# Will this change to a Trainium2 kernel pass its check?

The kernel runs 3 model parts in a row (w2v, aftf, olmo1) on the 8 cores of one Trainium2 chip. It is written with Tile and Bass and kept as a source tree under src/, which a build step joins into one file. The check builds it, runs it in the instruction-level simulator with the race detector on, and compares the outputs with a reference. The source before the change passes.

## The change

~~~diff
--- a/src/common/arena.py
+++ b/src/common/arena.py
@@ -47,6 +47,11 @@
     def turns(self, n, shape, dtype, name):
         places = [self._take(shape, dtype) for _ in range(n)]
         return Turns(lambda i: self.arena.sbuf.tile(shape, dtype, name=name, offset=places[i % n]))
+    def sub(self, size):
+        at = self.at
+        self.at += -(-size // ALIGN) * ALIGN
+        assert self.at <= self.end
+        return Space(self.arena, self.zone, at, self.at)
     def over(self):
         return Space(self.arena, self.zone, self.at, self.end)
 
--- a/src/common/mlp.py
+++ b/src/common/mlp.py
@@ -1,4 +1,5 @@
-from src.common.base import ACT, KT, P
+from src.common.base import ACT, BF16, F32, KT, P
+from src.common.section import Counter, free, section, wait
 from src.common.stream import row_tiles
 HID = 4096
 BLOCK = 512
@@ -12,37 +13,56 @@
     return loads
 class Pass:
     LEAD = 2
-    def __init__(self, env, blocks, h, b_up, acc, ups, hids, js=range(HID // BLOCK), cols=slice(None), release=True):
-        self.env, self.blocks, self.h, self.b_up, self.acc, self.cols = env, blocks, h, b_up, acc, cols
-        self.ups, self.hids, self.release, self.at, self.open = ups, hids, release, 0, {}
-        self.tiles = [j * TILES + i for j in js for i in range(TILES)]
+    def __init__(self, env, blocks, h, b_up, acc, banks, space, js=range(HID // BLOCK), cols=slice(None), release=True):
+        n = cols.stop - cols.start
+        self.env, self.blocks, self.h, self.b_up, self.acc, self.cols, self.release = env, blocks, h, b_up, acc, cols, release
+        self.tiles, self.at = [j * TILES + i for j in js for i in range(TILES)], 0
+        name = f"mlp{cols.start}_{self.tiles[0]}"
+        self.ups = [env.arena.bank(b, [P, n], F32, f"{name}_up{b}") for b in banks]
+        self.hids = [space.tile([P, n], BF16, f"{name}_hid{i}") for i in range(self.LEAD + 2)]
+        self.pe, self.act = Counter(env, f"{name}_pe"), Counter(env, f"{name}_act")
     def left(self):
         return len(self.tiles) + self.LEAD - self.at
-    def step(self, count=1):
-        for _ in range(min(count, self.left())):
-            if self.at < len(self.tiles):
-                self._up(self.tiles[self.at])
-            if self.at >= self.LEAD:
-                self._down(self.tiles[self.at - self.LEAD])
-            self.at += 1
     def run(self):
         self.step(self.left())
-        return self
-    def _up(self, t):
-        nc, (j, i), ps = self.env.nc, divmod(t, TILES), self.ups()
-        w = self.blocks[2 * j].view
+    def step(self, count):
+        steps, over = range(self.at, self.at + min(count, self.left())), []
+        self.at += len(steps)
+        self.gelu_at, self.touched, self.gelus = {}, [], []
+        with section(self.env, "mlp", self.pe, self.act) as done:
+            for n in steps:
+                if n < len(self.tiles):
+                    self._up(n)
+                if n >= self.LEAD:
+                    over += self._down(done, n - self.LEAD)
+            free(done, self.pe, [t for t in self.touched if not any(t is b.slot for b in over)])
+            free(done, self.act, self.gelus)
+        for block in over:
+            block.done()
+    def _up(self, n):
+        nc, t, ps, hid = self.env.nc, self.tiles[n], self.ups[n % len(self.ups)], self.hids[n % len(self.hids)]
+        (j, i), act = divmod(t, TILES), self.h[:, :, self.cols]
+        self.touched += [self.blocks[2 * j].slot, self.h, ps]
+        self.gelus += [ps, hid, self.b_up[0]]
+        wait(nc.tensor, self.act, self.gelu_at.get(n - len(self.ups)))
         for k in range(KT):
-            nc.tensor.matmul(ps[:], w[:, k, i * P : (i + 1) * P], self.h[:, k, :], start=k == 0, stop=k == KT - 1)
-        hid = self.open[t] = self.hids()
-        nc.scalar.activation(hid[:], ps[:], ACT.Gelu_apprx_tanh, bias=self.b_up[:, t : t + 1])
-    def _down(self, t):
-        nc, (j, i), hid = self.env.nc, divmod(t, TILES), self.open.pop(t)
-        w = self.blocks[2 * j + 1].view
+            w = self.blocks[2 * j].view[:, k, i * P : (i + 1) * P]
+            last = nc.tensor.matmul(ps[:], w, act[:, k, :], start=k == 0, stop=k == KT - 1)
+        wait(nc.scalar, self.pe, self.pe.up(last))
+        self.gelu_at[n] = self.act.up(nc.scalar.activation(hid[:], ps[:], ACT.Gelu_apprx_tanh, bias=self.b_up[1][:, t : t + 1]))
+    def _down(self, done, n):
+        nc, t, hid = self.env.nc, self.tiles[n], self.hids[n % len(self.hids)]
+        j, i = divmod(t, TILES)
+        self.touched += [self.blocks[2 * j + 1].slot, hid, *self.acc.held]
+        wait(nc.tensor, self.act, self.gelu_at.get(n))
         for m in range(KT):
             start = t == 0 and self.acc.opens_bank(m)
-            out = self.acc[m][:, self.cols]
-            nc.tensor.matmul(out, w[:, i, m * P : (m + 1) * P], hid[:], start=start, stop=t == HID_TILES - 1, skip_group_check=True)
-        if self.release and i == TILES - 1:
-            self.blocks[2 * j].done()
-            self.blocks[2 * j + 1].done()
+            w = self.blocks[2 * j + 1].view[:, i, m * P : (m + 1) * P]
+            last = nc.tensor.matmul(self.acc[m][:, self.cols], w, hid[:], start=start, stop=t == HID_TILES - 1, skip_group_check=True)
+        self.pe.up(last)
+        if not (self.release and i == TILES - 1):
+            return []
+        pair = self.blocks[2 * j : 2 * j + 2]
+        free(done, self.pe, [b.slot for b in pair if any(t is b.slot for t in self.touched)])
+        return pair
 
--- /dev/null
+++ b/src/common/section.py
@@ -0,0 +1,24 @@
+from contextlib import contextmanager
+class Counter:
+    def __init__(self, env, name):
+        self.sem, self.value = env.tc.alloc_semaphore(name), 0
+    def up(self, instruction):
+        instruction.then_inc(self.sem, 1)
+        self.value += 1
+        return self.value
+@contextmanager
+def section(env, name, *counters):
+    done = {}
+    for counter in counters:
+        counter.value = 0
+    with env.tc.tile_critical(name=name, done=done):
+        yield done
+def free(done, counter, tiles, value=None):
+    value = counter.value if value is None else value
+    if value:
+        held = done.setdefault((counter.sem, value), [])
+        held += [t for t in tiles if not any(t is h for h in held)]
+def wait(engine, counter, value):
+    if value is not None:
+        engine.wait_ge(counter.sem, value)
+
--- a/src/common/stream.py
+++ b/src/common/stream.py
@@ -4,7 +4,7 @@
 SLOT = 4096
 class Block:
     def __init__(self, stream, srcs):
-        self.stream, self.srcs, self.views, self.over = stream, srcs, None, False
+        self.stream, self.srcs, self.views, self.slot, self.over = stream, srcs, None, None, False
         assert all(s.shape[0] == P for s in srcs) and sum(s.shape[1] * s.shape[2] for s in srcs) <= SLOT
     @property
     def view(self):
@@ -30,6 +30,7 @@
         while self.loaded < min(upto, len(self.blocks)):
             block = self.blocks[self.loaded]
             slot, at, block.views = self.slots(), 0, []
+            block.slot = slot
             for src in block.srcs:
                 _, k, n = src.shape
                 block.views.append(slot[:, at : at + k * n].rearrange("p (k n) -> p k n", k=k))
--- a/src/schedule.py
+++ b/src/schedule.py
@@ -69,24 +69,23 @@
     z = tail.tile([P, KT, OWN], F32, "w2v_z")
     h2 = tail.tile([P, KT, OWN], BF16, "w2v_h2")
     y = env.hold.tile([P, KT, OWN], BF16, "y0")
-    every = slice(0, OWN)
-    hids = {c.stop: tail.turns(4, [P, c.stop - c.start], BF16, f"w2v_hid{c.start}_{c.stop}") for c in (NEXT, REST)}
+    next_hids, rest_hids = tail.sub(1024), tail.sub(1024)
     scratch = tail.over()
     zb = scratch.tile([P, KT, OWN], BF16, "w2v_zb")
     res = own.residual(env, scratch, *held["rows"])
     warm(env, 4, 3.0)
     own.out_project(env, w2v.w_o, lands.mix, res, z, zb)
-    wide_hids = scratch.turns(4, [P, OWN], BF16, "w2v_hid")
+    full_hids = scratch.sub(1536)
     own.norm(env, scratch, z, zb, h2)
     acc = Accumulators(env, (5, 6, 7), OWN, "w2v_acc")
-    def mlp(js, cols, hid, banks, release):
-        ups = arena.banks(banks, [P, cols.stop - cols.start], F32, "w2v_up_ps")
-        return Pass(env, w2v.mlp, h2[:, :, cols], env.cols["w2v_b_up"], acc, ups, hid, js, cols, release)
-    mlp(range(0, FULL), every, wide_hids, (0, 1, 2), True).run()
+    def mlp(js, cols, banks, space, release):
+        b_up = (env.cols.tiles["w2v"], env.cols["w2v_b_up"])
+        return Pass(env, w2v.mlp, h2, b_up, acc, banks, space, js, cols, release)
+    mlp(range(0, FULL), slice(0, OWN), (0, 1, 2), full_hids, True).run()
     own.add_bias(env, z)
-    mlp(range(FULL, 8), NEXT, hids[NEXT.stop], (0, 1, 2), False).run()
+    mlp(range(FULL, 8), NEXT, (0, 1, 2), next_hids, False).run()
     env.stream.pause()
-    rest = mlp(range(FULL, 8), REST, hids[REST.stop], (0, 1), True)
+    rest = mlp(range(FULL, 8), REST, (0, 1), rest_hids, True)
     output.add_up(env, acc, z, y, NEXT)
     x, a = y[:, :, NEXT], tail.over()
     load = tables.switch(env, tables.LOGEXP)
~~~

## Review

The diff rewrites Pass in src/common/mlp.py to run its steps in a critical section and changes its caller in src/schedule.py. What surrounds the hunk in src/schedule.py: which tiles live in tail and scratch, and how is the object named rest stepped after the hunk ends?

~~~text
$ cat -n src/schedule.py | sed -n '45,124p'
45	        lands = FirstLands(env)
46	        with session(env, lands, 3):
47	            state = first_part(env, weights, lands)
48	        lands = SecondLands(env)
49	        with session(env, lands, 5):
50	            state = second_part(env, weights, lands, state)
51	        lands = LastLands(env)
52	        with session(env, lands, 4):
53	            last_part(env, weights[2], lands, state)
54	def first_part(env, weights, lands):
55	    arena, (w2v, aftf, _) = env.arena, weights
56	    side = arena.space("lands", skip=12 * 1024)
57	    held = {}
58	    def more_loads():
59	        env.cols.load(env, env.hold, 6, "w2v", w2v_config.VECTORS, env.nc.gpsimd)
60	        env.cols.load(env, env.hold, 7, "rest", aftf_config.VECTORS + olmo1_config.VECTORS, env.nc.gpsimd)
61	        held["near"] = Near(env, side)
62	        held["rows"] = own.load_rows(env, side)
63	    attend(env, more_loads, w2v, lands.mix)
64	    env.cols.turn(env, "w2v")
65	    env.cols.turn(env, "rest")
66	    near = held["near"]
67	    near.exponentials()
68	    tail = arena.space("work")
69	    z = tail.tile([P, KT, OWN], F32, "w2v_z")
70	    h2 = tail.tile([P, KT, OWN], BF16, "w2v_h2")
71	    y = env.hold.tile([P, KT, OWN], BF16, "y0")
72	    every = slice(0, OWN)
73	    hids = {c.stop: tail.turns(4, [P, c.stop - c.start], BF16, f"w2v_hid{c.start}_{c.stop}") for c in (NEXT, REST)}
74	    scratch = tail.over()
75	    zb = scratch.tile([P, KT, OWN], BF16, "w2v_zb")
76	    res = own.residual(env, scratch, *held["rows"])
77	    warm(env, 4, 3.0)
78	    own.out_project(env, w2v.w_o, lands.mix, res, z, zb)
79	    wide_hids = scratch.turns(4, [P, OWN], BF16, "w2v_hid")
80	    own.norm(env, scratch, z, zb, h2)
81	    acc = Accumulators(env, (5, 6, 7), OWN, "w2v_acc")
82	    def mlp(js, cols, hid, banks, release):
83	        ups = arena.banks(banks, [P, cols.stop - cols.start], F32, "w2v_up_ps")
84	        return Pass(env, w2v.mlp, h2[:, :, cols], env.cols["w2v_b_up"], acc, ups, hid, js, cols, release)
85	    mlp(range(0, FULL), every, wide_hids, (0, 1, 2), True).run()
86	    own.add_bias(env, z)
87	    mlp(range(FULL, 8), NEXT, hids[NEXT.stop], (0, 1, 2), False).run()
88	    env.stream.pause()
89	    rest = mlp(range(FULL, 8), REST, hids[REST.stop], (0, 1), True)
90	    output.add_up(env, acc, z, y, NEXT)
91	    x, a = y[:, :, NEXT], tail.over()
92	    load = tables.switch(env, tables.LOGEXP)
93	    norm = aftf_own.first_norm(env, a, x)
94	    h = a.tile([P, KT, 64], BF16, "aftf_h")
95	    mix = a.tile([P, aftf_config.TOKENS], BF16, "aftf_mix")
96	    norm.mean()
97	    norm.variance(load, then=tables.GELU)
98	    aftf_own.gather_norm(env, norm, h, lands.h1)
99	    rest.step(4)
100	    near.turn()
101	    f = Features(env, a.over(), aftf, lands.h1, near.turned)
102	    f.biases()
103	    rest.step(6)
104	    f.keys()
105	    env.stream.more(3, f.last)
106	    f.values()
107	    f.turn_keys()
108	    f.denominator()
109	    f.gates()
110	    f.turn_values()
111	    f.mix(mix[:])
112	    env.links.scatter([(lands.mix1[:], mix[:])], "R p (S a) -> S p R a")
113	    rest.step(6)
114	    o = aftf_own.Own(env, a.over(), x, aftf.w_o, lands.mix1)
115	    o.project()
116	    def finish_rest():
117	        rest.run()
118	        output.add_up(env, acc, z, y, REST)
119	    return o, y, rest, finish_rest
120	def second_part(env, weights, lands, state):
121	    (_, aftf, olmo1), (o, y, rest, finish_rest) = weights, state
122	    fold = Fold(env, o.space, olmo1.glu)
123	    o.second_norm()
124	    flat = "p k t -> p (k t)"
~~~

The read shows rest stepped by 4, 6 and 6 at lines 99, 103 and 113 of src/schedule.py, then run at line 117; z and h2 lie in tail. The diff adds Space.sub in src/common/arena.py. How are offsets and PSUM banks handed out there?

~~~text
$ cat -n src/common/arena.py | sed -n '1,75p'
1	from math import prod
2	from concourse import mybir
3	from src.common.base import KIB
4	SLOT_BYTES = 8 * KIB
5	SLOTS = 16
6	ZONES = dict(hold=11 * KIB, lands=24 * KIB + 512, work=44 * KIB, ring=SLOTS * SLOT_BYTES)
7	LIMIT = 207 * KIB + 768
8	ALIGN = 32
9	BANK_BYTES = 2 * KIB
10	class Arena:
11	    def __init__(self, stack, tc):
12	        assert sum(ZONES.values()) <= LIMIT, sum(ZONES.values())
13	        self.sbuf = stack.enter_context(tc.sbuf_pool(name="arena", bufs=1))
14	        self.psum = stack.enter_context(tc.psum_pool(name="banks", bufs=1))
15	        self.base, at = {}, 0
16	        for name, size in ZONES.items():
17	            self.base[name] = at
18	            at += size
19	    @staticmethod
20	    def base_of_slot(n):
21	        return n * SLOT_BYTES
22	    def space(self, zone, skip=0, size=None):
23	        end = self.base[zone] + (ZONES[zone] if size is None else skip + size)
24	        assert end <= self.base[zone] + ZONES[zone]
25	        return Space(self, zone, self.base[zone] + skip, end)
26	    def bank(self, number, shape, dtype, name):
27	        assert number * BANK_BYTES + prod(shape[1:]) * mybir.dt.size(dtype) <= 8 * BANK_BYTES
28	        return self.psum.tile(shape, dtype, name=name, offset=number * BANK_BYTES)
29	    def banks(self, numbers, shape, dtype, name):
30	        return Turns(lambda i: self.bank(numbers[i % len(numbers)], shape, dtype, name))
31	class Turns:
32	    def __init__(self, make):
33	        self.make, self.count = make, 0
34	    def __call__(self):
35	        self.count += 1
36	        return self.make(self.count - 1)
37	class Space:
38	    def __init__(self, arena, zone, at, end):
39	        self.arena, self.zone, self.at, self.end = arena, zone, at, end
40	    def _take(self, shape, dtype):
41	        at, size = self.at, prod(shape[1:]) * mybir.dt.size(dtype)
42	        self.at += -(-size // ALIGN) * ALIGN
43	        assert self.at <= self.end, f"{self.zone}: {self.at - self.end} bytes too many"
44	        return at
45	    def tile(self, shape, dtype, name):
46	        return self.arena.sbuf.tile(shape, dtype, name=name, offset=self._take(shape, dtype))
47	    def turns(self, n, shape, dtype, name):
48	        places = [self._take(shape, dtype) for _ in range(n)]
49	        return Turns(lambda i: self.arena.sbuf.tile(shape, dtype, name=name, offset=places[i % n]))
50	    def over(self):
51	        return Space(self.arena, self.zone, self.at, self.end)
~~~

The diff rewrites Pass, adds Counter, and uses acc.held, cols.tiles and block slots; src/schedule.py line 81 builds Accumulators. Where over src/ are these, and OWN, NEXT, REST, FULL and the other users of Pass, defined?

~~~text
$ grep -rnE 'Pass\(|class |\.held|^(OWN|NEXT|REST|FULL|ALIGN)|NEXT, REST|tile_critical|wait_ge|alloc_semaphore' src
src/olmo1/config.py:8:OWN = 64
src/olmo1/fold.py:3:class Fold:
src/olmo1/loads.py:10:class Weights:
src/schedule.py:73:    hids = {c.stop: tail.turns(4, [P, c.stop - c.start], BF16, f"w2v_hid{c.start}_{c.stop}") for c in (NEXT, REST)}
src/schedule.py:84:        return Pass(env, w2v.mlp, h2[:, :, cols], env.cols["w2v_b_up"], acc, ups, hid, js, cols, release)
src/common/norm.py:7:class RowStats:
src/common/norm.py:23:class FeatureNorm:
src/common/arena.py:8:ALIGN = 32
src/common/arena.py:10:class Arena:
src/common/arena.py:31:class Turns:
src/common/arena.py:37:class Space:
src/common/stream.py:5:class Block:
src/common/stream.py:16:    with env.tc.tile_critical(name="fetch", done={(sem, 16 * len(transfers)): [tile]}):
src/common/stream.py:20:class Stream:
src/common/stream.py:23:        self.sems = [env.tc.alloc_semaphore(f"slot{i}") for i in range(SLOTS)]
src/common/mlp.py:13:class Pass:
src/common/lands.py:2:class FirstLands:
src/common/lands.py:10:class SecondLands:
src/common/lands.py:20:class LastLands:
src/common/project.py:2:class Accumulators:
src/common/project.py:6:        self.held = [env.arena.bank(b, [P, self.per, n], F32, f"{name}{i}") for i, b in enumerate(numbers)]
src/common/project.py:8:        return self.held[m // self.per][:, m % self.per, :]
src/common/project.py:12:        for i, bank in enumerate(self.held):
src/common/consts.py:4:class Consts:
src/common/columns.py:3:class Columns:
src/common/columns.py:17:        fetch(env, env.tc.alloc_semaphore(f"cols_{group}"), stage, transfers, queue)
src/common/env.py:4:class Env:
src/common/exchange.py:5:class Links:
src/aftf/config.py:4:OWN = 64
src/aftf/near.py:4:class Near:
src/aftf/near.py:12:        fetch(env, env.tc.alloc_semaphore("pos"), self.pos, [(self.pos[:], src)], env.nc.gpsimd)
src/aftf/mlp.py:4:class SharedMlp:
src/aftf/own.py:12:class Own:
src/aftf/features.py:4:class Features:
src/aftf/features.py:8:        self.heavy, self.held = space.tile(flat, BF16, "heavy"), space.tile(flat, BF16, "heavy_v")
src/aftf/features.py:32:        self.env.nc.vector.scalar_tensor_tensor(self.held[:], ps[:], self.bias[:, 1:2], self.heavy[:], ALU.add, ALU.mult)
src/aftf/features.py:48:        num = self._turn(self.held, "num", 2)
src/aftf/loads.py:6:class Weights:
src/build.py:43:class Module:
src/build.py:112:            self.edit(n.lineno, line.index(n.name.encode(), line.index(b"class " if isinstance(n, ast.ClassDef) else b"def ", n.col_offset) + 4), n.name, self.prefix + n.name)
(53 lines in all)
~~~

Space.tile places at an offset taken from its space, and Space.sub would take bytes in the same zone. Neither result showed when an overlapped tile is let go; OWN, NEXT, REST for w2v were not shown. The new ups are made once, in banks 0, 1 and 2: where over src/ are banks given out between steps?

~~~text
$ grep -rnE '\.banks?\(|Accumulators\(|banks|NEXT|REST\b|FULL|held_cols|cols\.tiles|\.turn\(' src
src/olmo1/finish.py:14:    ps = env.arena.bank(4 + t, [P, OUT], F32, "share_ps")
src/olmo1/glu.py:7:    banks = [arena.banks((2 * side, 2 * side + 1), [P, TOKENS], F32, f"glu_ps{side}") for side in range(2)]
src/olmo1/glu.py:11:            ps, w = banks[side](), blocks[i // 2 * 2 + side].view
src/olmo1/glu.py:27:        ps = env.arena.bank(4 * (1 - t % 2) + c, [P, BANK], F32, "down_ps")
src/schedule.py:30:from src.w2v.config import FULL, NEXT, OWN, REST
src/schedule.py:64:    env.cols.turn(env, "w2v")
src/schedule.py:65:    env.cols.turn(env, "rest")
src/schedule.py:73:    hids = {c.stop: tail.turns(4, [P, c.stop - c.start], BF16, f"w2v_hid{c.start}_{c.stop}") for c in (NEXT, REST)}
src/schedule.py:81:    acc = Accumulators(env, (5, 6, 7), OWN, "w2v_acc")
src/schedule.py:82:    def mlp(js, cols, hid, banks, release):
src/schedule.py:83:        ups = arena.banks(banks, [P, cols.stop - cols.start], F32, "w2v_up_ps")
src/schedule.py:85:    mlp(range(0, FULL), every, wide_hids, (0, 1, 2), True).run()
src/schedule.py:87:    mlp(range(FULL, 8), NEXT, hids[NEXT.stop], (0, 1, 2), False).run()
src/schedule.py:89:    rest = mlp(range(FULL, 8), REST, hids[REST.stop], (0, 1), True)
src/schedule.py:90:    output.add_up(env, acc, z, y, NEXT)
src/schedule.py:91:    x, a = y[:, :, NEXT], tail.over()
src/schedule.py:100:    near.turn()
src/schedule.py:118:        output.add_up(env, acc, z, y, REST)
src/common/norm.py:33:        self.stat = lambda what: env.arena.bank(bank, [P, self.n], F32, f"{name}_{what}")
src/common/norm.py:68:    ps = env.arena.bank(bank, [P, tiles], F32, f"{name}_ps")
src/common/warm.py:5:    ps = env.arena.bank(bank, [P, BANK], F32, "warm_ps")
src/common/arena.py:14:        self.psum = stack.enter_context(tc.psum_pool(name="banks", bufs=1))
src/common/arena.py:29:    def banks(self, numbers, shape, dtype, name):
src/common/arena.py:30:        return Turns(lambda i: self.bank(numbers[i % len(numbers)], shape, dtype, name))
src/common/project.py:6:        self.held = [env.arena.bank(b, [P, self.per, n], F32, f"{name}{i}") for i, b in enumerate(numbers)]
src/common/rows.py:4:    ps = env.arena.bank(bank, [tokens, KT, P], BF16, f"{name}_ps")
src/common/rows.py:11:    ps = env.arena.bank(bank, [P, KT, tokens], BF16, f"{name}_ps")
src/common/columns.py:21:        ps = env.arena.bank(bank, [P, total], BF16, f"turn_{group}")
src/aftf/near.py:22:            ps = self.env.arena.bank(3 + r % 2, [P, TILES, P], BF16, "near_turn")
src/aftf/mlp.py:9:        self.ups = env.arena.banks((2, 3), [P, TOKENS], F32, "aftf_up_ps")
src/aftf/mlp.py:10:        self.downs = env.arena.banks((4, 2, 3), [P, TOKENS], F32, "aftf_down_ps")
src/aftf/mlp.py:37:        nc, ps = self.env.nc, self.env.arena.bank(4, [P, KT, OWN], F32, "aftf_sum_ps")
src/aftf/own.py:23:        acc = Accumulators(self.env, (3,), OWN, "aftf_o_ps")
src/aftf/features.py:19:        ps = self.env.arena.bank(bank, [P, TOKENS], F32, f"aftf_proj{j}")
src/aftf/features.py:40:        ps = self.env.arena.bank(bank, [P, TILES, P], BF16, f"{name}_turn")
src/aftf/features.py:51:        acc = self.env.arena.bank(bank, [P, TOKENS], F32, f"{name}_ps")
src/w2v/mixing.py:9:        self.ps = env.arena.banks((0, 2), [P, HEADS, BANK], F32, "exp_ps")
src/w2v/mixing.py:10:        self.sum = env.arena.banks((4,), [P, HEADS, E + 1], F32, "mix_ps")
src/w2v/mixing.py:11:        self.turn_ps = env.arena.banks((5,), [P, P], BF16, "mix_turn")
src/w2v/mixing.py:20:    def more_banks(self):
(57 lines in all)
~~~

The diff enters tile_critical with a done map, as src/common/stream.py line 16 does. Where in docs does the handling of tile_critical, its done and its entry waits stand?

~~~text
$ grep -rnE 'tile_critical|done=|critical_done|def alloc_semaphore' docs
(library or docs, not printed)
~~~

In docs the file docs/trainium-docs/programming-models/02-tile.md treats critical sections from about line 118 on; src/aftf/features.py takes its banks from a parameter, and its calls are not yet read. What must done list, and which waits does a section make at entry and within?

~~~text
$ cat -n docs/trainium-docs/programming-models/02-tile.md | sed -n '116,172p'
(library or docs, not printed)
~~~

The grep named src/aftf/features.py lines 19, 40 and 51 as places giving out banks while rest is stepped at src/schedule.py lines 99 to 113. Which bank numbers do those lines receive, and could one overlap banks 0 or 1 held by rest?

~~~text
$ cat -n src/aftf/features.py | sed -n '1,75p'
1	from src.common.base import ACT, ALU, AX, BF16, F32, KT, P
2	from src.common.norm import bias_through
3	from src.aftf.config import TILES, TOKENS
4	class Features:
5	    def __init__(self, env, space, weights, h, near_t):
6	        self.env, self.weights, self.h, self.near_t = env, weights, h, near_t
7	        flat = [P, TOKENS]
8	        self.heavy, self.held = space.tile(flat, BF16, "heavy"), space.tile(flat, BF16, "heavy_v")
9	        self.gate, self.gated, self.inv = (space.tile(flat, F32, n) for n in ("gate", "gated", "den_inv"))
10	        self.rows = {n: space.tile([P, TILES, P], BF16, f"{n}_rows") for n in ("num", "den")}
11	        self.columns = {n: space.tile([P, 1], F32, n) for n in ("k_top", "k_shift", "half_bq")}
12	    def biases(self):
13	        env, kvq = self.env, self.weights.kvq.views
14	        shift = env.hold.tile([P, KT], BF16, "aftf_shift_a")
15	        env.nc.vector.tensor_copy(shift[:], env.cols["aftf_b_a"])
16	        self.bias = env.hold.tile([P, 3], F32, "kvq_bias")
17	        bias_through(env, 4, lambda j, k: kvq[j][:, k, :], shift, env.cols["aftf_b_k", 3], self.bias[:], "kvq_bias")
18	    def _project(self, j, bank):
19	        ps = self.env.arena.bank(bank, [P, TOKENS], F32, f"aftf_proj{j}")
20	        for k in range(KT):
21	            self.last = self.env.nc.tensor.matmul(ps[:], self.weights.kvq.views[j][:, k, :], self.h[:, :, k, :], start=k == 0, stop=k == KT - 1)
22	        return ps
23	    def keys(self):
24	        nc, b, ps = self.env.nc, self.bias[:, 0:1], self._project(0, 3)
25	        top, shift = self.columns["k_top"], self.columns["k_shift"]
26	        nc.vector.tensor_reduce(top[:], ps[:], axis=AX.X, op=ALU.max)
27	        nc.vector.tensor_tensor(top[:], top[:], b, ALU.add)
28	        nc.vector.tensor_tensor(shift[:], b, top[:], ALU.subtract)
29	        nc.scalar.activation(self.heavy[:], ps[:], ACT.Exp, bias=shift[:])
30	    def values(self):
31	        ps = self._project(1, 2)
32	        self.env.nc.vector.scalar_tensor_tensor(self.held[:], ps[:], self.bias[:, 1:2], self.heavy[:], ALU.add, ALU.mult)
33	    def gates(self):
34	        nc, ps, half = self.env.nc, self._project(2, 3), self.columns["half_bq"]
35	        nc.gpsimd.tensor_scalar(half[:], self.bias[:, 2:3], 0.5, None, ALU.mult)
36	        nc.scalar.activation(self.gate[:], ps[:], ACT.Tanh, bias=half[:], scale=0.5)
37	        nc.gpsimd.tensor_scalar(self.gate[:], self.gate[:], 1.0, 0.5, ALU.add, ALU.mult)
38	        self.weights.kvq.done()
39	    def _turn(self, x, name, bank):
40	        ps = self.env.arena.bank(bank, [P, TILES, P], BF16, f"{name}_turn")
41	        for t in range(TILES):
42	            self.env.nc.tensor.transpose(ps[:, t, :], x[:, t * P : (t + 1) * P], self.env.consts.identity[:])
43	        return ps
44	    def turn_keys(self):
45	        den = self._turn(self.heavy, "den", 4)
46	        self.env.nc.vector.tensor_copy(self.rows["den"][:], den[:])
47	    def turn_values(self):
48	        num = self._turn(self.held, "num", 2)
49	        self.env.nc.scalar.copy(self.rows["num"][:], num[:])
50	    def _sum(self, name, bank):
51	        acc = self.env.arena.bank(bank, [P, TOKENS], F32, f"{name}_ps")
52	        for r in range(TILES):
53	            c = slice(r * P, TOKENS)
54	            self.env.nc.tensor.matmul(acc[:, c], self.rows[name][:, r, :], self.near_t[:, r, c], start=r == 0, stop=r == TILES - 1, skip_group_check=True)
55	        return acc
56	    def denominator(self):
57	        self.env.nc.vector.reciprocal(self.inv[:], self._sum("den", 4)[:])
58	    def mix(self, out):
59	        nc, num = self.env.nc, self._sum("num", 2)
60	        nc.vector.tensor_tensor(self.gated[:], num[:], self.gate[:], ALU.mult)
61	        nc.vector.tensor_tensor(out, self.gated[:], self.inv[:], ALU.mult)
~~~

Features takes banks 2, 3 and 4 in its calls, none of 0 or 1. The diff delays block.done until after the section: when does Stream set views and slot, and can the delay leave one unset?

~~~text
$ cat -n src/common/stream.py | sed -n '1,60p'
1	from src.common.arena import SLOTS
2	from src.common.base import BF16, P
3	from src.common.order import wait_for
4	SLOT = 4096
5	class Block:
6	    def __init__(self, stream, srcs):
7	        self.stream, self.srcs, self.views, self.over = stream, srcs, None, False
8	        assert all(s.shape[0] == P for s in srcs) and sum(s.shape[1] * s.shape[2] for s in srcs) <= SLOT
9	    @property
10	    def view(self):
11	        (one,) = self.views
12	        return one
13	    def done(self):
14	        self.stream.release(self)
15	def fetch(env, sem, tile, transfers, queue=None, behind=None):
16	    with env.tc.tile_critical(name="fetch", done={(sem, 16 * len(transfers)): [tile]}):
17	        wait_for(env, env.tc.active_crit_inst, behind)
18	        for dst, src in transfers:
19	            (queue or env.nc.sync).dma_start(dst, src).then_inc(sem, 16)
20	class Stream:
21	    def __init__(self, env, slots):
22	        self.env, self.slots, self.blocks, self.loaded, self.freed = env, slots, [], 0, 0
23	        self.sems = [env.tc.alloc_semaphore(f"slot{i}") for i in range(SLOTS)]
24	        self.gate, self.paused = None, True
25	    def plan(self, loads):
26	        new = [Block(self, src if isinstance(src, list) else [src]) for src in loads]
27	        self.blocks += new
28	        return new
29	    def fill(self, upto):
30	        while self.loaded < min(upto, len(self.blocks)):
31	            block = self.blocks[self.loaded]
32	            slot, at, block.views = self.slots(), 0, []
33	            for src in block.srcs:
34	                _, k, n = src.shape
35	                block.views.append(slot[:, at : at + k * n].rearrange("p (k n) -> p k n", k=k))
36	                at += k * n
37	            fetch(self.env, self.sems[self.loaded % SLOTS], slot, list(zip(block.views, block.srcs)), behind=self.gate)
38	            self.loaded += 1
39	    def release(self, block):
40	        block.over = True
41	        while self.freed < len(self.blocks) and self.blocks[self.freed].over:
42	            self.freed += 1
43	        if not self.paused:
44	            self.fill(self.freed + SLOTS)
45	    def pause(self):
46	        self.paused = True
47	    def more(self, count, gate):
48	        self.gate = gate
49	        assert self.loaded + count <= self.freed + SLOTS
50	        self.fill(self.loaded + count)
51	    def resume(self, gate):
52	        self.paused, self.gate = False, gate
53	        self.fill(self.freed + SLOTS)
54	def row_tiles(w):
55	    return w[:, :].rearrange("(k p) n -> p k n", p=P)
56	def row_runs(w):
57	    return w[:, :].rearrange("(p k) n -> p k n", p=P)
~~~

The section page did not settle what an empty done map means, and rest is returned at src/schedule.py line 119. How often is rest stepped afterwards, and can a step with none left open an empty section?

~~~text
$ cat -n src/schedule.py | sed -n '120,165p'
120	def second_part(env, weights, lands, state):
121	    (_, aftf, olmo1), (o, y, rest, finish_rest) = weights, state
122	    fold = Fold(env, o.space, olmo1.glu)
123	    o.second_norm()
124	    flat = "p k t -> p (k t)"
125	    env.links.gather([(lands.h2[:].rearrange("p r k t -> p r (k t)"), o.h[:].rearrange(flat))], "R p f -> S p R f")
126	    finish_rest()
127	    m = SharedMlp(env, o.space.over(), aftf, lands.h2, env.cols["aftf_b_mup"])
128	    m.biases()
129	    warm(env, 4, 2.5)
130	    fold.step(16)
131	    env.stream.more(5, m.up(0))
132	    for i in range(1, aftf_config.HID_TILES):
133	        fold.step(4)
134	        m.up(i)
135	    for i in range(KT):
136	        m.down(i)
137	        fold.step(1)
138	    m.send(lands.share)
139	    warm(env, 2, 4.5)
140	    fold.step(16)
141	    y1 = env.hold.tile([P, KT, 64], BF16, "y1")
142	    m.add_up(lands.share, o.z, y1)
143	    space = env.arena.space("work")
144	    entry.norm_gather(env, space, y1, lands.unit)
145	    y1_rows = to_rows(env, space, 4, y1[:], 64, "y1")
146	    y0_rows = output.turn_rows(env, space, y)
147	    warm(env, 5, 2.0)
148	    fold.step(12)
149	    hid, first = glu.hidden(env, space, olmo1.glu, lands.unit)
150	    env.stream.resume(first)
151	    env.links.gather([(lands.y1, y1_rows[:])], "R t d -> S (R t) d", first)
152	    sent = output.send_rows(env, y0_rows, lands.y0, first)
153	    res = finish.residual(env, space, lands.y1)
154	    part = space.tile([P, olmo1_config.WIDTH], BF16, "part0")
155	    last = glu.down_product(env, olmo1.down, hid, part, 0)
156	    env.links.store(sent, [(env.outs[0][:, :], lands.y0)], last)
157	    wait_for(env, env.nc.sync.dma_start(env.outs[1][:, :], lands.y1), last)
158	    return space, hid, res, part
159	def last_part(env, weights, lands, state):
160	    space, hid, res, part = state
161	    parts = [part, space.tile([P, olmo1_config.WIDTH], BF16, "part1")]
162	    finish.send_share(env, lands, parts[0], 0)
163	    sent = []
164	    glu.down_product(env, weights.down, hid, parts[1], 1, {3: lambda: sent.append(finish.add_shares(env, lands, res, 0))})
165	    finish.send_share(env, lands, parts[1], 1)
~~~

The grep over src/ showed src/common/columns.py line 21 taking a bank for the tile turn_{group}, and the diff lists cols.tiles of w2v as the bias tile. Which tile does a column lookup return, what are FULL, NEXT, REST and OWN, and who takes banks 0 and 1 by number?

~~~text
$ grep -rnE 'tiles\[|self\.tiles|def __getitem__|FULL|NEXT|REST\b|OWN\b.*=|^TILES|bank=|FeatureNorm\(|RowStats\(|turn_rows|rows_|bias_through\(|warm\(|act_table|load_act|switch' src
src/olmo1/config.py:8:OWN = 64
src/olmo1/entry.py:7:    norm = FeatureNorm(env, space, 3, y1[:], y1, EPS, "olmo_fn")
src/olmo1/entry.py:8:    load = tables.switch(env, tables.LOGEXP)
src/schedule.py:30:from src.w2v.config import FULL, NEXT, OWN, REST
src/schedule.py:73:    hids = {c.stop: tail.turns(4, [P, c.stop - c.start], BF16, f"w2v_hid{c.start}_{c.stop}") for c in (NEXT, REST)}
src/schedule.py:77:    warm(env, 4, 3.0)
src/schedule.py:85:    mlp(range(0, FULL), every, wide_hids, (0, 1, 2), True).run()
src/schedule.py:87:    mlp(range(FULL, 8), NEXT, hids[NEXT.stop], (0, 1, 2), False).run()
src/schedule.py:89:    rest = mlp(range(FULL, 8), REST, hids[REST.stop], (0, 1), True)
src/schedule.py:90:    output.add_up(env, acc, z, y, NEXT)
src/schedule.py:91:    x, a = y[:, :, NEXT], tail.over()
src/schedule.py:92:    load = tables.switch(env, tables.LOGEXP)
src/schedule.py:118:        output.add_up(env, acc, z, y, REST)
src/schedule.py:129:    warm(env, 4, 2.5)
src/schedule.py:139:    warm(env, 2, 4.5)
src/schedule.py:146:    y0_rows = output.turn_rows(env, space, y)
src/schedule.py:147:    warm(env, 5, 2.0)
src/schedule.py:167:    warm(env, 4, 2.2)
src/common/norm.py:47:            warm()
src/common/norm.py:56:        return tables.switch(self.env, then, behind=last) if then else None
src/common/norm.py:66:def bias_through(env, bank, weights, shift, own, out, name):
src/common/warm.py:2:def warm(env, bank, us):
src/common/tables.py:5:def switch(env, name, behind=None):
src/common/tables.py:6:    return keep_behind(env, env.nc.scalar.preload_act_table_set(name), behind)
src/common/mlp.py:5:TILES = BLOCK // P
src/common/mlp.py:18:        self.tiles = [j * TILES + i for j in js for i in range(TILES)]
src/common/mlp.py:20:        return len(self.tiles) + self.LEAD - self.at
src/common/mlp.py:23:            if self.at < len(self.tiles):
src/common/mlp.py:24:                self._up(self.tiles[self.at])
src/common/mlp.py:26:                self._down(self.tiles[self.at - self.LEAD])
src/common/project.py:7:    def __getitem__(self, m):
src/common/columns.py:5:        self.views, self.places, self.tiles, self.staged = {}, {}, {}, {}
src/common/columns.py:10:        turned = self.tiles[group] = env.hold.tile([P, total], F32, f"cols_{group}")
src/common/columns.py:11:        stage = space.tile([total, P], BF16, f"rows_{group}")
src/common/columns.py:24:    def __getitem__(self, name):
src/common/columns.py:27:            return self.tiles[group][:, at : at + name[1]]
src/aftf/config.py:3:TILES = TOKENS // P
src/aftf/config.py:4:OWN = 64
src/aftf/mlp.py:16:        bias_through(env, 3, lambda i, k: up[:, k, i * P : (i + 1) * P], shift, self.b_up, self.bias[:], "aftf_up_bias")
src/aftf/own.py:7:    return FeatureNorm(env, space, 3, x, x, EPS, "aftf_fn", env.cols["aftf_g_a"])
(59 lines in all)
~~~

Stream.fill sets views; release fills to freed plus SLOTS unless the stream is paused, and cols.tiles is what a lookup slices. Lines 126 and 117 run rest once more; the values of FULL and OWN were not shown. Which w2v lines set these, free blocks before line 85, and take banks?

~~~text
$ grep -rnE 'resume|pause|fill\(|more\(|\.done\(|plan\(|^[A-Z, ]+ =|bank|Accumulators|mlp_loads|loads|FeatureNorm|def |\.tile\(' src/w2v
src/w2v/mixing.py:4:    def __init__(self, env, space, heads, bias, mix):
src/w2v/mixing.py:6:        self.ex = [[space.tile([P, SEG_TILES, HEADS, (b - a) * P], BF16, f"exp{s}{c}") for c, (a, b) in enumerate(CHUNKS)] for s in range(SEGS)]
src/w2v/mixing.py:9:        self.ps = env.arena.banks((0, 2), [P, HEADS, BANK], F32, "exp_ps")
src/w2v/mixing.py:10:        self.sum = env.arena.banks((4,), [P, HEADS, E + 1], F32, "mix_ps")
src/w2v/mixing.py:11:        self.turn_ps = env.arena.banks((5,), [P, P], BF16, "mix_turn")
src/w2v/mixing.py:13:    def exponentials(self, s, c, j):
src/w2v/mixing.py:20:    def more_banks(self):
src/w2v/mixing.py:21:        self.sum = self.env.arena.banks((4, 6), [P, HEADS, E + 1], F32, "mix_ps")
src/w2v/mixing.py:22:        self.turn_ps = self.env.arena.banks((5, 7), [P, P], BF16, "mix_turn")
src/w2v/mixing.py:23:    def sums(self, s, i):
src/w2v/mixing.py:35:    def turn(self, s, i):
src/w2v/config.py:2:TOKENS = 1280
src/w2v/config.py:3:TILES = TOKENS // P
src/w2v/config.py:4:SEG = 640
src/w2v/config.py:5:SEGS = TOKENS // SEG
src/w2v/config.py:7:E = 64
src/w2v/config.py:8:HEADS = 2
src/w2v/config.py:9:SCALE = 0.125
src/w2v/config.py:10:EPS = 1e-5
src/w2v/config.py:11:CHUNKS = ((0, 2), (2, 5))
src/w2v/config.py:12:HALF = SEG // 2
src/w2v/config.py:13:TAIL, EVEN, ODD = 32, 64, 64
src/w2v/config.py:14:OWN = TAIL + EVEN + ODD
src/w2v/config.py:15:REST = slice(0, TAIL + EVEN)
src/w2v/config.py:16:NEXT = slice(TAIL + EVEN, OWN)
src/w2v/config.py:18:FULL = 3
src/w2v/config.py:19:VECTORS = ["w2v_b_o", "w2v_g_m", "w2v_b_m", "w2v_b_up", "w2v_b_down"]
src/w2v/output.py:4:def add_up(env, acc, z, y, cols):
src/w2v/output.py:6:def turn_rows(env, space, y):
src/w2v/output.py:10:def send_rows(env, rows, land, behind):
src/w2v/maxima.py:4:    def __init__(self, env, space, heads):
src/w2v/maxima.py:6:        self.part = [space.tile([P, SEG_TILES, HEADS, 2], F32, f"max_part{s}") for s in range(SEGS)]
src/w2v/maxima.py:7:        self.minus = [space.tile([P, SEG_TILES, P], BF16, f"max_minus{s}") for s in range(SEGS)]
src/w2v/maxima.py:8:        self.ps = env.arena.banks((6, 7), [P, HALF], F32, "max_ps")
src/w2v/maxima.py:12:    def step(self, count):
src/w2v/maxima.py:19:    def rows(self, s, c):
src/w2v/maxima.py:23:        ps = self.env.arena.bank(5, [P, last - first, P], BF16, "max_turn")
src/w2v/own.py:4:from src.common.norm import FeatureNorm
src/w2v/own.py:5:from src.common.project import Accumulators, project
src/w2v/own.py:9:def load_rows(env, space):
(93 lines in all)
~~~

The lines show OWN 160, NEXT 64 wide, REST 96 wide and FULL 3, so rest has 22 steps, 16 taken and 6 left for run. Where is the stream resumed or filled, which blocks are freed before the first section, and what shares the work zone?

~~~text
$ grep -rnE 'stream\.(resume|fill|plan)|\.done\(|^KT|KT = |TOKENS =|HID_TILES =|SLOTS\b|space\.tile\(.*(KT|TOKENS|HID|flat|WIDTH)|space\.turns' src
src/olmo1/config.py:2:TOKENS = 256
src/olmo1/config.py:5:KT2 = WIDTH // P
src/olmo1/config.py:7:HID_TILES = HID // P
src/olmo1/fold.py:7:        self.second = space.turns(4, [P, PAIR], BF16, "fold_second")
src/olmo1/glu.py:5:    out = space.tile([P, HID_TILES, TOKENS], BF16, "olmo_hid")
src/olmo1/glu.py:6:    silus = space.turns(2, [P, TOKENS], F32, "silu")
src/olmo1/glu.py:20:            blocks[i - 1].done()
src/olmo1/glu.py:21:            blocks[i].done()
src/olmo1/entry.py:6:    unit = space.tile([P, KT, OWN], BF16, "olmo_unit")
src/schedule.py:9:from src.common.arena import SLOTS, Arena
src/schedule.py:38:        env.stream = Stream(env, env.arena.space("ring").turns(SLOTS, [P, SLOT], BF16, "slot"))
src/schedule.py:39:        plan = env.stream.plan
src/schedule.py:150:    env.stream.resume(first)
src/schedule.py:154:    part = space.tile([P, olmo1_config.WIDTH], BF16, "part0")
src/schedule.py:161:    parts = [part, space.tile([P, olmo1_config.WIDTH], BF16, "part1")]
src/common/norm.py:11:        self.stats = space.turns(turns, [P, pair, 2, stats], F32, "row_stats")
src/common/norm.py:12:        self.mv = space.turns(turns, [P, pair, aggr], F32, "row_mv")
src/common/norm.py:13:        self.rstd = space.turns(turns, [P, pair], F32, "row_rstd")
src/common/base.py:6:KT = D // P
src/common/arena.py:5:SLOTS = 16
src/common/arena.py:6:ZONES = dict(hold=11 * KIB, lands=24 * KIB + 512, work=44 * KIB, ring=SLOTS * SLOT_BYTES)
src/common/stream.py:1:from src.common.arena import SLOTS
src/common/stream.py:23:        self.sems = [env.tc.alloc_semaphore(f"slot{i}") for i in range(SLOTS)]
src/common/stream.py:37:            fetch(self.env, self.sems[self.loaded % SLOTS], slot, list(zip(block.views, block.srcs)), behind=self.gate)
src/common/stream.py:44:            self.fill(self.freed + SLOTS)
src/common/stream.py:49:        assert self.loaded + count <= self.freed + SLOTS
src/common/stream.py:53:        self.fill(self.freed + SLOTS)
src/common/mlp.py:6:HID_TILES = HID // P
src/common/mlp.py:46:            self.blocks[2 * j].done()
src/common/mlp.py:47:            self.blocks[2 * j + 1].done()
src/common/lands.py:6:        self.h1 = space.tile([P, CORES, KT, 64], BF16, "land_h1")
src/common/lands.py:13:        self.h2 = space.tile([P, CORES, KT, 64], BF16, "land_h2")
src/common/lands.py:14:        self.share = space.tile([P, CORES, KT * 64], BF16, "land_share")
src/common/lands.py:15:        self.unit = space.tile([P, CORES, KT, 64], BF16, "land_unit")
src/aftf/config.py:2:TOKENS = 512
src/aftf/config.py:6:HID_TILES = 4
src/aftf/near.py:7:        self.pos = space.tile([P, TILES, TOKENS], BF16, "pos")
src/aftf/near.py:8:        self.rows = space.tile([P, TILES, TOKENS], BF16, "near_rows")
src/aftf/mlp.py:7:        self.hid = space.tile([P, HID_TILES, TOKENS], BF16, "aftf_hid")
src/aftf/mlp.py:8:        self.part = space.tile([P, CORES, KT, OWN], BF16, "aftf_part")
(58 lines in all)
~~~

The grep showed no w2v resume or release line in its first 40 of 58 lines, so the load state at line 85 stays open, as does the full sum of the work zone. The orders inside and between sections are closed. What does the check return?

## Verdict

1. Pass.step becomes a tile_critical section with a done map. Tile ordered PE against ACT before; the counters pe and act do so inside now.
2. PSUM reuse: _up waits for the gelu of step n - len(ups); ACT waits for pe of its own up. _down waits for the gelu of n.
3. Four hids: down(n) is issued at step n+2, before up(n+4), whose pe count the overwriting gelu awaits.
4. Across sections gelu_at is empty, but body instructions get Tile's waits; ps and hid are listed under act, ps, hid, h2, acc and slots under pe, each at reached values. Slots freed early have no later use.
5. Counts: rest has 20 tiles and 22 steps; 4, 6 and 6 leave 6, so no section is empty. A section of downs alone would leave act unused.
6. The ups of rest hold banks 0 and 1; Features takes 2, 3 and 4, Near 3 and 4, SharedMlp 2 to 4. No overlap in the lines read.
7. Hids need 1280, 512 and 768 bytes, below 1536, 1024 and 1024. The share of the tail for the NEXT and REST hids grows from 1280 to 2048 bytes; whether 44 KiB always suffices is open, likely yes.
8. Blocks are released after the section, so blocks 0 to 5 must be loaded at line 85. Open, as no resume in w2v was shown; 16 slots likely suffice. By line 105 ten steps free two pairs, as before.
The last risk weighs most and likely comes out well.

Forecast: passes.

## The check

~~~text
tile_stack_w2v_aftf_olmo1.py: 40 modules, 1337 lines
Relative error of output 0 in the simulator: 3.455e-03
Relative error of output 1 in the simulator: 4.429e-03
Relative error of output 2 in the simulator: 5.473e-03
1 passed
~~~

## What the pass rests on

The changed kernel passed with relative errors of 3.455e-03, 4.429e-03 and 5.473e-03, so the block and work zone risks left open did not fire. Does the safety of the hid tiles inside a section rest on the wait for gelu n in _down of src/common/mlp.py?

Inside a section Tile adds no waits between body instructions. The wait on act in _down lets PE read hid n only after the gelu of step n wrote it. Without it, down(n) follows up(n+2), whose own wait reaches gelu n+2-len(ups): gelu n-1 with three ups, and gelu n with two ups, where the section holds these steps. So in the two passes on banks 0, 1 and 2 nothing orders the write of hid n by ACT before the read by PE, and the race detector should report a RaceCondition on a hid tile, likely of the first pass.

~~~diff
--- a/src/common/mlp.py
+++ b/src/common/mlp.py
@@ -54,7 +54,6 @@
         nc, t, hid = self.env.nc, self.tiles[n], self.hids[n % len(self.hids)]
         j, i = divmod(t, TILES)
         self.touched += [self.blocks[2 * j + 1].slot, hid, *self.acc.held]
-        wait(nc.tensor, self.act, self.gelu_at.get(n))
         for m in range(KT):
             start = t == 0 and self.acc.opens_bank(m)
             w = self.blocks[2 * j + 1].view[:, i, m * P : (m + 1) * P]
~~~

The build should succeed, since every count stays the same. The simulator run should then end in a data race: a RaceCondition between the gelu on ACT that writes a hid tile mlp0_0_hid and a matmul on PE that reads it.

~~~text
tile_stack_w2v_aftf_olmo1.py: 40 modules, 1336 lines
E   concourse.bass_interp.WorkerRaceCondition: Worker process crashed during simulation: 1 (exit code 1), 2 (exit code 1), 3 (exit code 1), 4 (exit code 1), 5 (exit code 1), 6 (exit code 1), 7 (exit code 1), 8 (exit code 1)
E   Worker 1 raised bass_rust.RaceCondition: Single-core race (core 0)
E   READ(mlp0_0_hid0_1313) without proper synchronization with prior op WRITE(mlp0_0_hid0_1313) which is Activation instruction #95, but this READ is only synchronized with Activation instructions through #94.
E   Prior Instruction I-1328 : ACT Activation wait:S[mlp0_0_pe]>=1 out=[dt.bfloat16@mlp0_0_hid0_1313_set:[[160, 128], [1, 160]]] in=[dt.float32@mlp0_0_up0_1310_set:[[160, 128], [1, 160]], dt.float32@cols_w2v_202_set+24:[[64, 128], [1, 1]], 1, 0] func=ActivationFunctionType.Gelu_apprx_tanh  update:S[mlp0_0_act]++1 layer=timed_kernel
E   Current Instruction I-1349 :  PE Matmult wait:S[slot4]>=16 out=[dt.float32@w2v_acc0_1307_set:[[480, 128], [1, 160]]] in=[dt.bfloat16@mlp0_0_hid0_1313_set:[[160, 128], [1, 160]], dt.bfloat16@slot_462_set:[[4096, 128], [1, 128]]] start_tensor_calc=True stop_tensor_calc=False tile_size=(128, 128) tile_position=(0, 0)  layer=timed_kernel
E   Prior WRITE AP: PhysicalAccessPattern(ap=[[160, 128], [1, 160]], offset=0, dtype=dt.bfloat16, dynamic_ap_info=None, memref='mlp0_0_hid0_1313', memsetref='mlp0_0_hid0_1313_set', shape_register=None, bass_ap=None)
E   Current READ AP: PhysicalAccessPattern(ap=[[160, 128], [1, 160]], offset=0, dtype=dt.bfloat16, dynamic_ap_info=None, memref='mlp0_0_hid0_1313', memsetref='mlp0_0_hid0_1313_set', shape_register=None, bass_ap=None)
E   Shadow view of prior WRITE:1003
E   Shadow view of current READ:1003
E   Prior Instruction Traceback:
E     File "test_sim_stack_w2v_aftf_olmo1.py", line 1161, in test_tile_stack_w2v_aftf_olmo1
E       _rtest()
E     File "test_sim_stack_w2v_aftf_olmo1.py", line 867, in test_tile_stack_w2v_aftf_olmo1
E       _ret = tile_stack_w2v_aftf_olmo1_kernel(tc, ins, outs)
E     File "src/main.py:6, in tile_stack_w2v_aftf_olmo1_kernel
E       schedule__run(tc, ins, outs)
E     File "src/schedule.py:47, in schedule__run
E       state = schedule__first_part(env, weights, lands)
E     File "src/schedule.py:84, in schedule__first_part
E       mlp(range(0, w2v_config__FULL), slice(0, w2v_config__OWN), (0, 1, 2), full_hids, True).run()
E     File "src/common/mlp.py:27, in run
E       self.step(self.left())
E     File "src/common/mlp.py:35, in step
E       self._up(n)
E     File "src/common/mlp.py:52, in _up
E       self.gelu_at[n] = self.act.up(nc.scalar.activation(hid[:], ps[:], common_base__ACT.Gelu_apprx_tanh, bias=self.b_up[1][:, t : t + 1]))
E   Current Instruction Traceback:
E     File "test_sim_stack_w2v_aftf_olmo1.py", line 1161, in test_tile_stack_w2v_aftf_olmo1
E       _rtest()
E     File "test_sim_stack_w2v_aftf_olmo1.py", line 867, in test_tile_stack_w2v_aftf_olmo1
E       _ret = tile_stack_w2v_aftf_olmo1_kernel(tc, ins, outs)
E     File "src/main.py:6, in tile_stack_w2v_aftf_olmo1_kernel
E       schedule__run(tc, ins, outs)
E     File "src/schedule.py:47, in schedule__run
E       state = schedule__first_part(env, weights, lands)
E     File "src/schedule.py:84, in schedule__first_part
E       mlp(range(0, w2v_config__FULL), slice(0, w2v_config__OWN), (0, 1, 2), full_hids, True).run()
E     File "src/common/mlp.py:27, in run
E       self.step(self.left())
E     File "src/common/mlp.py:37, in step
...
E     File "src/common/mlp.py:60, in _down
E       last = nc.tensor.matmul(self.acc[m][:, self.cols], w, hid[:], start=start, stop=t == common_mlp__HID_TILES - 1, skip_group_check=True)
E   caused by RuntimeError: in instruction I-1349: OpDebugInfo(OpDebugInfoData { op_name: None, tensorizer_id: None, filename: Some("tile_stack_w2v_aftf_olmo1.py"), lineno: Some(597), bass_funcname: Some("common_mlp__Pass._down"), kernel_name: Some("test_tile_stack_w2v_aftf_olmo1:timed_kernel"), 
E   (The other workers' errors are in this exception's `raised`, and on stderr.)
1 failed
~~~

## Why

According to docs/trainium-docs/programming-models/02-tile.md, Tile adds no waits between the instructions of a tile_critical body. In src/common/mlp.py the wait on the act counter in _down orders PE's read of a hid tile after the gelu on ACT that writes it in the same section. The changed kernel passed; with that one line removed, the race detector raised RaceCondition on mlp0_0_hid0: the matmul was synchronized with Activation instructions only through #94, while the write was #95. The runs do not isolate the other waits, the done map, the PSUM banks or the late release of blocks. In these runs the kernel passed where PE's read of each hid tile was ordered after ACT's write, and failed where the read of mlp0_0_hid0 was not.

Read before the verdict: src/schedule.py:45-124, src/common/arena.py:1-75, docs/trainium-docs/programming-models/02-tile.md:116-172, src/aftf/features.py:1-75, src/common/stream.py:1-60, src/schedule.py:120-165.
